# Will this change to a Trainium2 kernel pass its check?

The kernel runs 4 model parts in a row (falcon, t5enc, olmo, t5dec) on the 8 cores of one Trainium2 chip. It is written with Tile and Bass and kept as a source tree under src/, which a build step joins into one file. The check builds it, runs it in the instruction-level simulator with the race detector on, and compares the outputs with a reference. The source before the change passes.

## The change

~~~diff
--- a/src/common/products.py
+++ b/src/common/products.py
@@ -10,6 +10,9 @@
     return inst
 def onto_columns(w, x, m, ks=range(KD)):
     return ((w[:, k, m * P : (m + 1) * P], x[:, k, :]) for k in ks)
+def onto_every(w, x, n, j, ks=range(KD)):
+    w = w[:].rearrange("p k (q n) -> p k n q", n=n)
+    return ((w[:, k, j, :], x[:, k, :]) for k in ks)
 def onto_tokens(x, w, ks=range(KD)):
     return ((x[:, k, :], w[:, k, :]) for k in ks)
 def keep_warm(layer, bank, n):
--- a/src/olmo/layer.py
+++ b/src/olmo/layer.py
@@ -28,15 +28,16 @@
         self.sc, self.pr, self.pn, self.pts, self.x2ps, self.yn = {}, {}, {}, {}, {}, {}
         self.gu, self.fs, self.own_ss, self.gu_fresh, self.ys = {}, {}, {}, set(), []
     def load_first(self, behind):
+        self.stream(qkv_loads(self), behind=behind, in_flight=IN_FLIGHT, name="olmo_qkv")
+    def load_more(self, behind):
         self.stream(small_loads(self), together=True, name="olmo_small")
-        self.stream(qkv_loads(self), behind=behind, in_flight=IN_FLIGHT, name="olmo_qkv")
+        self.stream(o_load(self), behind=behind, name="olmo_o")
         make_matrices(self)
-    def load_more(self, behind):
-        self.stream(o_load(self), behind=behind, name="olmo_o")
     @contextmanager
-    def exchange(self):
+    def exchange(self, also, slots):
         landing_tiles(self)
-        with self.block(SLOTS):
+        self.lands(*also)
+        with self.block(SLOTS + slots):
             name_slots(self.ex)
             yield
     def qkv(self, x):
@@ -64,8 +65,8 @@
         send_statistics(self, 6)
         project(self, v[0], "w_v", 0, range(4, KD))
         evacuate(self, "act", self.v[0][:], v[0][:])
-    def attention(self):
-        self.keep_warm(4, 0)
+    def attention(self, fill):
+        fill(0, 7)
         qk_scales(self, 6)
         self.gate_up = gate_up_loads(self)
         self.stream(self.gate_up[:GATE_UP_EARLY], behind=self.ex.arrived["ssq"], name="olmo_gate_up")
@@ -105,19 +106,25 @@
         probs_T(self, 1, (4, 5))
         mix_heads(self, 1, (6, 7))
         make_late_matrices(self)
-    def output_projection(self):
+    def output_projection(self, fill):
         x_part(self, 0, (0, 1, 2, 3))
-        self.keep_warm(11, 7)
+        fill(1, 6)
         o_project(self, 0, (4, 5))
-        self.keep_warm(3, 6)
+        self.keep_warm(3, 7)
         o_project(self, 1, (4, 5))
-        loads = [*self.gate_up[GATE_UP_EARLY:], *down_loads(self)]
-        self.stream(loads, behind=self.ex.arrived["y0"], in_flight=IN_FLIGHT, name="olmo_down")
-        x_part(self, 1, (6, 7, 4, 5))
-        keep_warm_in(self, self.x2ps[1, 0][:], 14)
-    def hidden(self, load_next):
+        x_part(self, 1, (6, 7))
+        fill(2, 5)
+        self.down_loads = down_loads(self)
+        loads = [*self.gate_up[GATE_UP_EARLY:], *self.down_loads[:2]]
+        self.stream(loads, behind=self.ex.arrived["y0"], in_flight=IN_FLIGHT, name="olmo_gate_up2")
+        x_part(self, 1, (4,), first=2)
+        keep_warm_in(self, self.x2ps[1, 0][:], 3)
+    def hidden(self, store_late, load_next):
         y_norm(self, 0)
         y_parts(self, 0)
+        x_part(self, 1, (5,), first=3)
+        store_late()
+        self.stream(self.down_loads[2:], name="olmo_down")
         early, late = range(0, 4), range(4, 8)
         gate_up_open(self, early)
         gate_up(self, early, range(0, 2), slice(0, P))
--- a/src/olmo/oproj.py
+++ b/src/olmo/oproj.py
@@ -19,8 +19,8 @@
         times(s, yb[:, d], ps[1 - c][:], s.ga[:, d])
     s.ys.append(ys)
     s.ex.gather(f"y{i}", s.y_all[i][:], ys[:], **COLUMNS)
-def x_part(s, i, banks):
-    for q, b in enumerate(banks):
+def x_part(s, i, banks, first=0):
+    for q, b in enumerate(banks, first):
         ps = s.x2ps[i, q] = s.bank(b, [P, 4, P], F32, "x2")
         cuts = [divmod(4 * q + j, 2) for j in range(4)]
         blocks = [s.x[i][:, r * CW + h : (r + 1) * CW : 2] for r, h in cuts]
--- a/src/olmo/plan.py
+++ b/src/olmo/plan.py
@@ -13,16 +13,17 @@
     "y_all0": 48, "y_all1": 52.0625, "y_own0": 56.125, "y_own1": 56.65625, "ssq_all": 57.1875,
     "xT": 58, **{f"{name}{i}": 66 + 4 * i + n for n, name in enumerate(TABLES) for i in range(NT)},
     "wd0": 58, "wd1": 66, "wd2": 172, "wd3": 180,
-    "grow": 87, "gm8": 88.5, "ang4": 89, "comb": 90, "rep8": 90.53125, "sel4": 90.78125,
-    "wo": 96, "late": 96, "sums": 100,
-    **{f"w{name}{n}": 104 + 8 * n + 4 * j for n in range(6) for j, name in enumerate("gu")}, "wg6": 152, "wu6": 76,
+    "grow": 76, "gm8": 77.5, "ang4": 78, "comb": 79, "rep8": 79.53125, "sel4": 79.78125,
+    "wo": 86, "late": 96, "sums": 100,
+    **{f"w{name}{n}": at + 4 * j for n, at in enumerate((116, 124, 132, 140, 96, 104)) for j, name in enumerate("gu")},
+    "wg6": 148, "wu6": 156,
 }
 SHELVES = ((0, 20), (74, 76))
 PLAN = Plan(PLACES, SHELVES)
 BEHIND = {"y0": "ssq", "part0": "mix0", "part1": "mix1", "x": "ssq", ("rows", 1): "y1"}
 SLOTS = 7
 IN_FLIGHT = 4
-GATE_UP_EARLY = 2
+GATE_UP_EARLY = 6
 def name_slots(ex):
     for name in ("ssq", "mix0", "mix1", "y1"):
         ex.slot(name)
--- a/src/schedule.py
+++ b/src/schedule.py
@@ -6,6 +6,7 @@
 from src.t5dec.layer import Decoder
 from src.t5enc.config import input_shard_spec as spec_t5enc
 from src.t5enc.layer import Encoder
+from src.t5enc.plan import LATE_SLOTS
 LAYERS = {
     "falcon": (Falcon, spec_falcon),
     "t5enc": (Encoder, spec_t5enc),
@@ -32,15 +33,16 @@
             t5enc.attention()
         with stage("t5enc.feed_forward"):
             x = t5enc.feed_forward(load_next=olmo.load_first, load_more=olmo.load_more)
-    with olmo.exchange():
+    late_rows = lambda n, bank: t5enc.late_rows(olmo.ex, n, bank)
+    with olmo.exchange(t5enc.late_landings(), LATE_SLOTS):
         with stage("olmo.qkv"):
             olmo.qkv(x)
         with stage("olmo.attention"):
-            olmo.attention()
+            olmo.attention(late_rows)
         with stage("olmo.output_projection"):
-            olmo.output_projection()
+            olmo.output_projection(late_rows)
         with stage("olmo.hidden"):
-            olmo.hidden(load_next=t5dec.load_first)
+            olmo.hidden(store_late=t5enc.store_late_rows, load_next=t5dec.load_first)
         with stage("olmo.down_product"):
             olmo.down_product(load_more=t5dec.load_more)
         with stage("olmo.final_rows"):
--- a/src/t5dec/plan.py
+++ b/src/t5dec/plan.py
@@ -11,7 +11,7 @@
     **{f"{name}{n}": 177.5 + 0.5 * (3 * n + i) for n in range(5) for i, name in enumerate(("gs", "gl", "us"))},
     **{f"mem{n}": 136 + 4 * n for n in range(OWN_TILES)}, "wg2": 136, "wu2": 141, "wg3": 146, "wu3": 151,
     **{f"wd{n}": 156 + 2.5 * n for n in range(4)},
-    "g_a_row": 160, "g_c_row": 84, "g_m_row": 84.5,
+    "g_a_row": 76, "g_c_row": 84, "g_m_row": 84.5,
     "mix1_all": 0, "u1_all": 4, "mix2_all": 8, "u2_all": 12, "outg": 16, "hid_all": 74,
     "kT": 28, "hT": 40, "v": 44,
 }
--- a/src/t5enc/config.py
+++ b/src/t5enc/config.py
@@ -32,6 +32,7 @@
     A8 M3 A9 N4 P10 Y3 P11 X1 M4 A10 A11 F0.0 N5 O2 O3 M5
 """
 FEED_FORWARD = """
-    F0.1 X2 F0.2 F0.3 X3 O4 O5 X4 F0.4 X5 I0 G1 G2 G3 D0 D1 W0 G4 W1 G5 L0 D2 W2 D3 D4 W3 D5 W4 L1 W5
+    F0.1 X2 F0.2 F0.3 X3 O4 O5 X4 F0.4 X5 I0 G1 G2 G3 D0 D1 W0 L0 G4 W1 G5 L1 D2 W2 D3 W3
 """
+LATE_ROWS = ((4, 0, 256), (5, 0, 128), (5, 128, 256))
 
--- a/src/t5enc/ffn.py
+++ b/src/t5enc/ffn.py
@@ -2,16 +2,17 @@
 from src.common.handover import rows_to_owners
 from src.common.hw import CW, P, tokens
 from src.common.order import let_sync_see
-from src.common.products import accumulate, evacuate, gelu, onto_tokens, times, times_rows
+from src.common.products import accumulate, evacuate, gelu, onto_every, onto_tokens, times, times_rows
 from src.common.sections import gated_section
 from src.t5enc.config import HANDED, NF, NT
 from src.t5enc.oproj import ffn_columns
-from src.t5enc.plan import N_GU, hid_view, mix_view, out_view, slots, ssq_group, xy_view
+from src.t5enc.plan import LATE, N_GU, N_OUT, hid_view, mix_view, out_view, slots, ssq_group, xy_view
 from src.t5enc.qkv import two_halves
 def hidden_products(e, i, j, bank):
     xy, halves = slots(xy_view(e, i)), two_halves(bank)
-    e.project(halves[:, 0:1], e.w_g, xy, (j,))
-    return e.project(halves[:, 1:2], e.w_u, xy, (j,))
+    for n, w in enumerate((e.w_g, e.w_u)):
+        last = e.products(halves[:, n, :], onto_every(w, xy, NF, j))
+    return last
 def scale_hidden(e, i, j, bank):
     return times_rows(e, two_halves(e.gu[j % N_GU]), two_halves(bank), e.rb2[i % 2][:])
 def gelu_tile(e, j):
@@ -47,10 +48,8 @@
     e.spread("hid", i, hid_view(e, i), e.hid[i % N_GU][:])
     e.nc.gpsimd.nop()
     e.ex.covered(e.arrive("hid", i, [hid_view(e, i)]), ("hid", i))
-def down(e, i, lo, hi):
-    if i >= HANDED + 2 and lo == 0:
-        e.ex.settle("rows")
-    bank = e.next_bank()
+def down(e, i, lo, hi, bank=None):
+    bank = bank or e.next_bank()
     for m in range(lo // P, hi // P):
         residual = [(e.xyraw[:, m, tokens(i)], e.consts.ident[:])]
         e.products(bank[:, tokens(m)], residual, first=m == lo // P, last=False, skip_group_check=True)
@@ -59,21 +58,23 @@
         e, bank[:, lo:hi], hidden, first=False, each=lambda product: e.ex.covered(product, ("hid", i)),
         skip_group_check=True,
     )
-    evacuate(e, "act", e.outp[i % 2][:, lo:hi], bank[:, lo:hi])
-def send_out(e, i, lo, hi):
-    src = e.outp[i % 2][:, lo:hi]
+    evacuate(e, "act", e.outp[i % N_OUT][:, lo:hi], bank[:, lo:hi])
+def send_out(e, i, lo, hi, ex=None):
+    src = e.outp[i % N_OUT][:, lo:hi]
     if i < HANDED:
         e.spread("out", i, out_view(e, i)[:, :, lo:hi], src)
         rows_to_owners(e.ex, ("own", i), e.own_rows[:, i, :], src)
         return
-    e.ex.to_rank0(("rows", i), out_view(e, i), [(slice(lo, hi), src)], own=True, settle="rows", last=hi == CW)
+    ex = ex or e.ex
+    ex.to_rank0(("rows", i), out_view(e, i), [(slice(lo, hi), src)], own=True, settle="rows", last=hi == CW)
 def store_out(e, i):
     if i < HANDED:
         e.arrive("out", i, [out_view(e, i)], hold=True)
     e.store(e.out[i * P : (i + 1) * P, :], flat(out_view(e, i)))
     if i == NT - 1:
         return
-    seen = [hid_view(e, n) for n in ((i,) if i < NT - 2 else (i, i + 1))] + [out_view(e, i)]
+    seen = [] if i in LATE else [hid_view(e, i)]
+    seen.append(out_view(e, i))
     if i == 0:
         seen += [mix_view(e, n) for n in range(NT)] + [t[:] for t in (*e.xy, *e.ssq)]
     let_sync_see(e, seen, one_by_one=True)
--- a/src/t5enc/layer.py
+++ b/src/t5enc/layer.py
@@ -3,18 +3,18 @@
 from src.common.exchange import COLUMNS
 from src.common.handover import Handed, own_columns
 from src.common.hw import CW, F32, KD, P, tokens
-from src.common.order import reload_arithmetic, run
+from src.common.order import let_sync_see, reload_arithmetic, run
 from src.common.products import keep_warm
 from src.common.program import Layer
 from src.common.sections import GATED, Steps
 from src.common.softmax import exponents
 from src.t5enc.attention import attend, normalize, scores, send_mix, softmax, transpose_p
-from src.t5enc.config import ATTENTION, DH, FEED_FORWARD, HANDED, HAND_OVER, NF, NT, START
+from src.t5enc.config import ATTENTION, DH, FEED_FORWARD, HANDED, HAND_OVER, LATE_ROWS, NF, NT, START
 from src.t5enc.ffn import down, ffn_unit, ffn_up, send_hid, send_out, store_out
 from src.t5enc.oproj import ffn_columns, ffn_row, ffn_row_on_pool, ffn_stats, project_o, residual_t, send_xy
 from src.t5enc.plan import (
-    O_BANK, PLAN, PT_BANKS, RINGS, SCRATCH, SLOTS, S_BANKS, XT_O, attention_tiles, bias_loads, down_loads,
-    exchange_tiles, first_tiles, gain_loads, mix_view, out_view, qkv_loads, up_loads,
+    HID, LATE, O_BANK, PLAN, PT_BANKS, RINGS, SCRATCH, SLOTS, S_BANKS, ZONE, attention_tiles, bias_loads, down_loads,
+    exchange_tiles, first_tiles, gain_loads, hid_view, mix_view, out_view, qkv_loads, up_loads,
 )
 from src.t5enc.qkv import first_k, project_qk, project_v, row_broadcast, row_stats, scale_qk, transpose_x
 class Encoder(Layer):
@@ -44,7 +44,7 @@
         exchange_tiles(self)
         self._late_constants()
     def exchange(self):
-        self.lands(self.zone[:, 0 : XT_O // 2], self.scratch[:, SCRATCH // 2 - 16 :])
+        self.lands(self.late_zone[:, 0 : HID], self.zone[:, ZONE // 2 - 16 :], self.scratch[:, SCRATCH // 2 - 16 :])
         self.lands(*self.xy, *self.ssq, self.own_rows)
         return self.block(SLOTS)
     def attention(self):
@@ -62,6 +62,18 @@
         self.use_banks("feed_forward", banks)
         run(FEED_FORWARD, steps)
         return Handed([out_view(self, i) for i in range(HANDED)], own=self.own_rows)
+    def late_landings(self):
+        return [out_view(self, i) for i in LATE]
+    def late_rows(self, ex, n, bank):
+        i, lo, hi = LATE_ROWS[n]
+        with self.nc.named_scope("t5enc.late_rows"):
+            down(self, i, lo, hi, self.bank(bank))
+            send_out(self, i, lo, hi, ex)
+        if n == len(LATE_ROWS) - 1:
+            let_sync_see(self, [hid_view(self, i) for i in LATE], one_by_one=True)
+    def store_late_rows(self):
+        for i in LATE:
+            store_out(self, i)
     def _constants(self):
         nc = self.nc
         self.consts.make_late()
@@ -146,11 +158,10 @@
             else:
                 reload_arithmetic(self, self.colf[:, 0:1])
         def dn(i):
-            for cols in [(0, CW)] if i < NT - 1 else [(0, P), (P, CW)]:
-                down(self, i, *cols)
-                send_out(self, i, *cols)
+            down(self, i, 0, CW)
+            send_out(self, i, 0, CW)
         def load_down(_):
             self.stream(down_loads(self), behind=self.ex.arrived["xy", NT - 2], name="t5enc_down")
-        load = lambda n: self.load_next[n](self.ex.arrived["hid", NT - 1])
+        load = lambda n: self.load_next[n](self.ex.arrived["out", 0])
         return {"F": up, "G": unit, "D": dn, "W": lambda i: store_out(self, i), "L": load, "I": load_down}
 
--- a/src/t5enc/plan.py
+++ b/src/t5enc/plan.py
@@ -8,10 +8,11 @@
 N_GU = 3
 SSQ_GROUPS = ((0,), (1,), (2, 3), (4, 5))
 N_HID = 4
+N_OUT = 4
 PLACES = {
     **{f"xy{i}": 32 + 4 * i for i in range(NT)},
     "w_k": 92, "w_q": 100, "w_v": 108, "w_d": 96, "ssq_in0": 92, "ssq_in1": 92.5, "ssq_in2": 93, "ssq_in3": 94,
-    "zone": 116, "scratch": 164,
+    "zone": 116, "late_zone": 140.03125, "scratch": 164,
     "w_u": 0, "kt": 20, "qt": 23, "rb": 26, "xs": 29, "w_g": 56,
     **{f"bias{h}": 76 + 2.75 * h for h in range(HEADS)},
     "junk": 87, "mixq0": 87, "mixq1": 87.5, "mixt0": 88, "mixt1": 88.5,
@@ -19,26 +20,30 @@
     "w_o": 188, "v": 196, "xres": 199.0625, "own_rows": 204.5,
     **{f"gu{n}": 76 + 0.5 * n for n in range(N_GU)}, **{f"gl{n}": 77.5 + 0.25 * n for n in range(N_GU)},
     **{f"rb2_{n}": 78.25 + 0.5 * n for n in range(2)}, **{f"hid{n}": 79.25 + 1.25 * n for n in range(N_GU)},
-    **{f"outp{n}": 83 + 0.5 * n for n in range(2)}, **{f"sst{n}": 84 + 0.5 * n for n in range(2)},
+    "outp0": 83, "outp1": 83.5, "outp2": 85, "outp3": 85.5, **{f"sst{n}": 84 + 0.5 * n for n in range(2)},
 }
 SHELVES = ((202.0625, 204.5),)
 PLAN = Plan(PLACES, SHELVES)
 RINGS = dict(start=(3, 4, 5, 6, 7, 0, 1, 2), attention=(3,), hand_over=(4, 5, 6, 7, 3), feed_forward=range(8))
 PT_BANKS, O_BANK, S_BANKS = (0, 1), 2, (4, 6)
-ZONE, MIX_O, XT_O, HID_O, XYRAW_O = 48 * KB, 0, 8 * KB, (24 * KB, 34 * KB, 0, 10 * KB), 44 * KB
+ZONE, LATE_ZONE, HID, XYRAW_O = 24 * KB + 32, 23 * KB, 10 * KB, 20 * KB
 SN_O = OUT_O = 0
 PB_O = SN_O + N_SN * T * 4
 PT_O = PB_O + N_PB * T * 2
 SCRATCH = PT_O + N_PT * T * 2
-SLOTS = 4 * NT + len(SSQ_GROUPS) + HANDED + 1
+LATE = (NT - 2, NT - 1)
+SLOTS = 4 * NT - len(LATE) + len(SSQ_GROUPS) + HANDED + 1
+LATE_SLOTS = len(LATE) + 1
 def slots(landed):
     return flat(landed).rearrange("p (k t) -> p k t", t=P)
 def mix_view(e, i):
-    return view(e.zone, MIX_O + 4096 * i, [8, 2 * P])
+    zone, at = (e.late_zone, HID * i) if i < 2 else (e.zone, 4 * KB * (i - 2))
+    return view(zone, at, [8, 2 * P])
 def xy_view(e, i):
     return e.xy[i][:].rearrange("p (r c) -> p r c", r=8)
 def hid_view(e, i):
-    return view(e.zone, HID_O[i % N_HID], [8, NF * P])
+    late, n = i % N_HID < 2, i % 2
+    return view(e.late_zone if late else e.zone, HID * n, [8, NF * P])
 def out_view(e, i):
     return view(e.scratch, OUT_O + 4096 * i, [8, CW])
 def ssq_group(i):
@@ -52,9 +57,8 @@
     e.tile("g_a", [P, KD])
     e.tile("g_m", [P, 2])
 def attention_tiles(e):
-    e.tile("zone", [P, ZONE // 2])
-    e.tile("scratch", [P, SCRATCH // 2])
-    e.xt, e.xyraw = view(e.zone, XT_O, [KD, T]), view(e.zone, XYRAW_O, [2, T])
+    e.make(dict(zone=[ZONE // 2], late_zone=[LATE_ZONE // 2], scratch=[SCRATCH // 2]))
+    e.xt, e.xyraw = view(e.zone, 0, [KD, T]), view(e.late_zone, XYRAW_O, [2, T])
     e.bias = e.numbered("bias", HEADS, [P, STRIP])
     e.make(dict(
         junk=[D], xs=[NT, CW], qt=[2, T], kt=[2, T], v=[NT, HEADS, DH + 1], xres=[2, T], w_o=[KD, CW], w_g=[KD, FC],
@@ -74,7 +78,7 @@
     e.tile("w_d", [P, 8 * NF, CW])
     e.gu, e.gl = e.numbered("gu", N_GU, [P, 2 * P]), e.numbered("gl", N_GU, [P, P])
     e.rb2 = e.numbered("rb2_", 2, [P, P], F32)
-    e.hid, e.outp = e.numbered("hid", N_GU, [P, NF * P]), e.numbered("outp", 2, [P, CW])
+    e.hid, e.outp = e.numbered("hid", N_GU, [P, NF * P]), e.numbered("outp", N_OUT, [P, CW])
     e.sst = e.numbered("sst", 2, [P, 8 * 32])
     e.tile("own_rows", [P, HANDED, CW])
 def gain_loads(e):
@@ -93,5 +97,6 @@
             loads += in_cuts(t, by_tile(e.ins[name][:, :]), [cut])
     return loads
 def down_loads(e):
-    return in_cuts(e.w_d, by_tile(e.ins["w_down"][:, :]), ((0, 20), (20, 40)))
+    src, dst = e.ins["w_down"].rearrange("(r p j) n -> p r j n", p=P, j=NF), e.w_d[:].rearrange("p (r j) n -> p r j n", j=NF)
+    return [Load(e.w_d, src[:, lo : lo + 4], dst[:, lo : lo + 4]) for lo in (0, 4)]
 
~~~

## Review

The diff splits the old zone of t5enc into zone and late_zone, and holds two late row tiles over into the olmo block. The question for this look is how src/t5enc/plan.py places these tiles and the tiles beside them, and how large each tile is.

~~~text
$ cat -n src/t5enc/plan.py | sed -n '1,80p'
1	from concourse import bass
2	from src.common.arena import KB, Plan, flat, view
3	from src.common.hw import CW, D, F32, KD, P
4	from src.common.stream import Load, by_partition, by_tile, in_cuts
5	from src.t5enc.config import DH, FC, HANDED, HEADS, NB, NF, NT, STRIP, T
6	N_SN, N_PB, N_PT = 2, 4, 8
7	N_XY = 3
8	N_GU = 3
9	SSQ_GROUPS = ((0,), (1,), (2, 3), (4, 5))
10	N_HID = 4
11	PLACES = {
12	    **{f"xy{i}": 32 + 4 * i for i in range(NT)},
13	    "w_k": 92, "w_q": 100, "w_v": 108, "w_d": 96, "ssq_in0": 92, "ssq_in1": 92.5, "ssq_in2": 93, "ssq_in3": 94,
14	    "zone": 116, "scratch": 164,
15	    "w_u": 0, "kt": 20, "qt": 23, "rb": 26, "xs": 29, "w_g": 56,
16	    **{f"bias{h}": 76 + 2.75 * h for h in range(HEADS)},
17	    "junk": 87, "mixq0": 87, "mixq1": 87.5, "mixt0": 88, "mixt1": 88.5,
18	    "xyp0": 89, "xyp1": 89.5, "xyp2": 90, "sq0": 90.5, "sq1": 91, "sq2": 91.5,
19	    "w_o": 188, "v": 196, "xres": 199.0625, "own_rows": 204.5,
20	    **{f"gu{n}": 76 + 0.5 * n for n in range(N_GU)}, **{f"gl{n}": 77.5 + 0.25 * n for n in range(N_GU)},
21	    **{f"rb2_{n}": 78.25 + 0.5 * n for n in range(2)}, **{f"hid{n}": 79.25 + 1.25 * n for n in range(N_GU)},
22	    **{f"outp{n}": 83 + 0.5 * n for n in range(2)}, **{f"sst{n}": 84 + 0.5 * n for n in range(2)},
23	}
24	SHELVES = ((202.0625, 204.5),)
25	PLAN = Plan(PLACES, SHELVES)
26	RINGS = dict(start=(3, 4, 5, 6, 7, 0, 1, 2), attention=(3,), hand_over=(4, 5, 6, 7, 3), feed_forward=range(8))
27	PT_BANKS, O_BANK, S_BANKS = (0, 1), 2, (4, 6)
28	ZONE, MIX_O, XT_O, HID_O, XYRAW_O = 48 * KB, 0, 8 * KB, (24 * KB, 34 * KB, 0, 10 * KB), 44 * KB
29	SN_O = OUT_O = 0
30	PB_O = SN_O + N_SN * T * 4
31	PT_O = PB_O + N_PB * T * 2
32	SCRATCH = PT_O + N_PT * T * 2
33	SLOTS = 4 * NT + len(SSQ_GROUPS) + HANDED + 1
34	def slots(landed):
35	    return flat(landed).rearrange("p (k t) -> p k t", t=P)
36	def mix_view(e, i):
37	    return view(e.zone, MIX_O + 4096 * i, [8, 2 * P])
38	def xy_view(e, i):
39	    return e.xy[i][:].rearrange("p (r c) -> p r c", r=8)
40	def hid_view(e, i):
41	    return view(e.zone, HID_O[i % N_HID], [8, NF * P])
42	def out_view(e, i):
43	    return view(e.scratch, OUT_O + 4096 * i, [8, CW])
44	def ssq_group(i):
45	    return next(n for n, group in enumerate(SSQ_GROUPS) if i in group)
46	def ssq_view(e, i):
47	    n = ssq_group(i)
48	    view = e.ssq[n][:].rearrange("p (r k c) -> p r k c", r=8, c=32)
49	    return view[:, :, SSQ_GROUPS[n].index(i), :]
50	def first_tiles(e):
51	    e.w_qkv = e.tiles(("w_q", "w_k", "w_v"), [P, KD, CW])
52	    e.tile("g_a", [P, KD])
53	    e.tile("g_m", [P, 2])
54	def attention_tiles(e):
55	    e.tile("zone", [P, ZONE // 2])
56	    e.tile("scratch", [P, SCRATCH // 2])
57	    e.xt, e.xyraw = view(e.zone, XT_O, [KD, T]), view(e.zone, XYRAW_O, [2, T])
58	    e.bias = e.numbered("bias", HEADS, [P, STRIP])
59	    e.make(dict(
60	        junk=[D], xs=[NT, CW], qt=[2, T], kt=[2, T], v=[NT, HEADS, DH + 1], xres=[2, T], w_o=[KD, CW], w_g=[KD, FC],
61	        w_u=[KD, FC], flip=[P], split=[2 * NT], split2=[2 * NT],
62	    ))
63	    e.make(dict(
64	        rb=[T], colf=[32], rowf=[32], g_af=[KD], ssx=[NT], rstd=[NT], ssq2=[8 * NT], rstd2=[NT], nmax=[2 * 2 * NT],
65	        rinv=[NT * HEADS],
66	    ), F32)
67	    e.ssqcol = e.numbered("ssqcol", 2, [P, 32])
68	    e.ssqrow = [e.tile(f"ssqrow{n}", [P, 32 * len(group)]) for n, group in enumerate(SSQ_GROUPS)]
69	def exchange_tiles(e):
70	    e.xy = e.numbered("xy", NT, [P, 16 * P])
71	    e.ssq = [e.tile(f"ssq_in{n}", [P, 8 * 32 * len(group)]) for n, group in enumerate(SSQ_GROUPS)]
72	    e.mixq, e.mixt = e.numbered("mixq", 2, [P, CW]), e.numbered("mixt", 2, [P, 2 * P])
73	    e.xyp, e.sq = e.numbered("xyp", N_XY, [P, 2 * P]), e.numbered("sq", N_XY, [P, 2 * P])
74	    e.tile("w_d", [P, 8 * NF, CW])
75	    e.gu, e.gl = e.numbered("gu", N_GU, [P, 2 * P]), e.numbered("gl", N_GU, [P, P])
76	    e.rb2 = e.numbered("rb2_", 2, [P, P], F32)
77	    e.hid, e.outp = e.numbered("hid", N_GU, [P, NF * P]), e.numbered("outp", 2, [P, CW])
78	    e.sst = e.numbered("sst", 2, [P, 8 * 32])
79	    e.tile("own_rows", [P, HANDED, CW])
80	def gain_loads(e):
~~~

Lines 11 to 43 give the byte places: the old zone holds mix tiles from 0, xt from 8 KB and hid at 24, 34, 0 and 10 KB; the new views lay hid0 on mix0, hid1 on mix1 and hid2 on mix2 to mix4. The look follows from the FFN hunks: what do send_hid, down, send_out and store_out in src/t5enc/ffn.py wait for?

~~~text
$ cat -n src/t5enc/ffn.py | sed -n '1,80p'
1	from src.common.arena import flat
2	from src.common.handover import rows_to_owners
3	from src.common.hw import CW, P, tokens
4	from src.common.order import let_sync_see
5	from src.common.products import accumulate, evacuate, gelu, onto_tokens, times, times_rows
6	from src.common.sections import gated_section
7	from src.t5enc.config import HANDED, NF, NT
8	from src.t5enc.oproj import ffn_columns
9	from src.t5enc.plan import N_GU, hid_view, mix_view, out_view, slots, ssq_group, xy_view
10	from src.t5enc.qkv import two_halves
11	def hidden_products(e, i, j, bank):
12	    xy, halves = slots(xy_view(e, i)), two_halves(bank)
13	    e.project(halves[:, 0:1], e.w_g, xy, (j,))
14	    return e.project(halves[:, 1:2], e.w_u, xy, (j,))
15	def scale_hidden(e, i, j, bank):
16	    return times_rows(e, two_halves(e.gu[j % N_GU]), two_halves(bank), e.rb2[i % 2][:])
17	def gelu_tile(e, j):
18	    return gelu(e, e.gl[j % N_GU][:], e.gu[j % N_GU][:, 0:P])
19	def multiply(e, i, j):
20	    out = e.hid[i % N_GU][:, tokens(j)]
21	    return times(e, out, e.gl[j % N_GU][:], e.gu[j % N_GU][:, P : 2 * P])
22	def ffn_up(e, i, j):
23	    bank = e.next_bank()
24	    hidden_products(e, i, j, bank)
25	    def activate():
26	        scale_hidden(e, i, j, bank)
27	        gelu_tile(e, j)
28	    return activate, lambda: multiply(e, i, j)
29	def ffn_unit(e, i):
30	    banks, rb2, s = [e.next_bank() for _ in range(NF)], e.rb2[i % 2], e.ffn_steps
31	    done = {
32	        s.at("products", NF): [e.w_g, e.w_u, e.xy[i]],
33	        s.at("scaled", NF): [*banks, rb2],
34	        s.at("gated", NF): [],
35	        s.at("multiplied", NF): [*e.gu, *e.gl, e.hid[i % N_GU]],
36	    }
37	    hooks = {}
38	    if i + 1 < NT:
39	        done[s.at("multiplied", 3)] = [e.ssq[ssq_group(i + 1)], e.sst[(i + 1) % 2]]
40	        hooks[3] = lambda: ffn_columns(e, i + 1)
41	    gated_section(
42	        e, s, NF, done, products=lambda j: hidden_products(e, i, j, banks[j]),
43	        scale=lambda j: scale_hidden(e, i, j, banks[j]), gate=lambda j: gelu_tile(e, j),
44	        multiply=lambda j: multiply(e, i, j), buffers=N_GU, lag=1, hooks=hooks,
45	    )
46	def send_hid(e, i):
47	    e.spread("hid", i, hid_view(e, i), e.hid[i % N_GU][:])
48	    e.nc.gpsimd.nop()
49	    e.ex.covered(e.arrive("hid", i, [hid_view(e, i)]), ("hid", i))
50	def down(e, i, lo, hi):
51	    if i >= HANDED + 2 and lo == 0:
52	        e.ex.settle("rows")
53	    bank = e.next_bank()
54	    for m in range(lo // P, hi // P):
55	        residual = [(e.xyraw[:, m, tokens(i)], e.consts.ident[:])]
56	        e.products(bank[:, tokens(m)], residual, first=m == lo // P, last=False, skip_group_check=True)
57	    hidden = onto_tokens(slots(hid_view(e, i)), e.w_d[:, :, lo:hi], range(8 * NF))
58	    accumulate(
59	        e, bank[:, lo:hi], hidden, first=False, each=lambda product: e.ex.covered(product, ("hid", i)),
60	        skip_group_check=True,
61	    )
62	    evacuate(e, "act", e.outp[i % 2][:, lo:hi], bank[:, lo:hi])
63	def send_out(e, i, lo, hi):
64	    src = e.outp[i % 2][:, lo:hi]
65	    if i < HANDED:
66	        e.spread("out", i, out_view(e, i)[:, :, lo:hi], src)
67	        rows_to_owners(e.ex, ("own", i), e.own_rows[:, i, :], src)
68	        return
69	    e.ex.to_rank0(("rows", i), out_view(e, i), [(slice(lo, hi), src)], own=True, settle="rows", last=hi == CW)
70	def store_out(e, i):
71	    if i < HANDED:
72	        e.arrive("out", i, [out_view(e, i)], hold=True)
73	    e.store(e.out[i * P : (i + 1) * P, :], flat(out_view(e, i)))
74	    if i == NT - 1:
75	        return
76	    seen = [hid_view(e, n) for n in ((i,) if i < NT - 2 else (i, i + 1))] + [out_view(e, i)]
77	    if i == 0:
78	        seen += [mix_view(e, n) for n in range(NT)] + [t[:] for t in (*e.xy, *e.ssq)]
79	    let_sync_see(e, seen, one_by_one=True)
~~~

The layer hunks of the diff lead to src/t5enc/layer.py, since it calls the functions whose tiles now move: the question is in which order the attention, hand-over and feed-forward steps run, where the landings are declared, and on which banks.

~~~text
$ cat -n src/t5enc/layer.py | sed -n '20,98p'
20	class Encoder(Layer):
21	    def __init__(self, program, ins, out):
22	        super().__init__(program, ins, out, PLAN)
23	        self.ffn_steps = Steps(self.tc, "ffn", GATED)
24	    def use_banks(self, phase, tiles=None):
25	        tiles = tiles or {n: self.bank(n) for n in range(8) if n in RINGS[phase]}
26	        self.next_bank = Ring(tiles[n] for n in RINGS[phase]).next
27	    def spread(self, kind, i, dst, src):
28	        self.ex.broadcast((kind, i), dst, src, **COLUMNS)
29	    def arrive(self, kind, i, tiles, hold=False):
30	        return self.ex.arrive((kind, i), tiles, hold=hold)
31	    def load_first(self):
32	        first_tiles(self)
33	        with self.nc.allow_non_contiguous_dma(reason="256 gains, 2 per partition"):
34	            self.stream(gain_loads(self), together=True, name="t5enc_gains")
35	        self.stream(qkv_loads(self), name="t5enc_qkv")
36	    def start(self, x):
37	        self.x = x.tiles
38	        attention_tiles(self)
39	        self.use_banks("start")
40	        self._constants()
41	        exponents(self, self.junk[:, 0:1], self.consts.ident[:, 0:1])
42	        self.stream([*bias_loads(self), *up_loads(self)], name="t5enc_up")
43	        run(START, self._start_steps())
44	        exchange_tiles(self)
45	        self._late_constants()
46	    def exchange(self):
47	        self.lands(self.zone[:, 0 : XT_O // 2], self.scratch[:, SCRATCH // 2 - 16 :])
48	        self.lands(*self.xy, *self.ssq, self.own_rows)
49	        return self.block(SLOTS)
50	    def attention(self):
51	        self.pt_bank, self.o_bank = [self.bank(n) for n in PT_BANKS], self.bank(O_BANK)
52	        self.use_banks("attention")
53	        self.s = [self.bank(n, (P, 1024)) for n in S_BANKS]
54	        run(ATTENTION, self._attention_steps())
55	    def feed_forward(self, load_next, load_more):
56	        self.load_next = (load_next, load_more)
57	        banks = [self.bank(n) for n in range(8)]
58	        self.pt_bank, self.o_bank = [banks[n] for n in PT_BANKS], banks[O_BANK]
59	        steps = self._attention_steps() | self._feed_forward_steps()
60	        self.use_banks("hand_over", banks)
61	        run(HAND_OVER, steps)
62	        self.use_banks("feed_forward", banks)
63	        run(FEED_FORWARD, steps)
64	        return Handed([out_view(self, i) for i in range(HANDED)], own=self.own_rows)
65	    def _constants(self):
66	        nc = self.nc
67	        self.consts.make_late()
68	        for col in (*self.ssqcol, self.colf):
69	            nc.vector.memset(col[:], 0.0)
70	        nc.vector.memset(self.v[:, :, :, DH : DH + 1], 1.0)
71	        nc.vector.tensor_copy(self.g_af[:], self.g_a[:])
72	    def _late_constants(self):
73	        nc = self.nc
74	        for i in range(NT):
75	            own_columns(self, "gpsimd", self.xs[:, i, :], self.x[i])
76	        for ssq in self.ssq:
77	            nc.gpsimd.memset(ssq[:], 0.0)
78	        zero_one(self, self.flip, base=1 - P, pattern=[[1, P]], step=1)
79	    def _start_steps(self):
80	        evacs, first = [], []
81	        def project_k(i):
82	            if i == 0:
83	                first.extend(self.next_bank() for _ in range(2))
84	                first_k(self, first, 0, KD // 2)
85	            elif i == 1:
86	                first_k(self, first, KD // 2, KD)
87	                evacs.extend(lambda n=n, bank=bank: scale_qk(self, 1, n, bank) for n, bank in enumerate(first))
88	            else:
89	                evacs.append(project_qk(self, 1, i))
90	        return {
91	            "B": lambda n: keep_warm(self, view(self.next_bank(), 0, [4, P], F32), n),
92	            "T": lambda i: transpose_x(self, i),
93	            "U": lambda i: row_stats(self, i),
94	            "R": lambda i: row_broadcast(self, self.split[:, 2 * i : 2 * i + 2], self.rb[:, tokens(i)]),
95	            "K": project_k,
96	            "E": lambda i: evacs.pop(0)(),
97	            "Q": lambda i: project_qk(self, 0, i)(),
98	            "V": lambda b: project_v(self, b)(),
~~~

store_out lines 70 to 79 show the sync engine being made to see tiles, and _late_constants lines 72 to 78 touch no zone. The hazards are late hid4, hid5, xyraw and w_d shared with olmo tiles, mix and hid landings crossing, and the slots. From the olmo plan hunk: where do the olmo tiles lie and how large are they?

~~~text
$ cat -n src/olmo/plan.py | sed -n '1,80p'
1	from src.common.arena import Plan, flat
2	from src.common.constants import mark, zero_one
3	from src.common.hw import ALU, CW, D, F32, KD, N_CORES, P
4	from src.common.stream import Load, by_tile, weight
5	from src.olmo.config import F, FT, H, NT, T, YW
6	TABLES = ("ca_q", "sa_q", "ca_k", "sa_k")
7	PLACES = {
8	    "w_q0": 20, "w_q1": 24, "w_k0": 28, "w_k1": 188, "w_v0": 192, "w_v1": 196,
9	    "prob0": 20, "prob1": 21, "qh0": 23, "kh0": 23.5, "qh1": 24, "kh1": 24.5,
10	    "x2T": 20, **{f"hT{m}": 28 + m / 2 for m in range(FT)}, "yn0": 188, "yn1": 192,
11	    **{f"part{i}_{n}": 188 + 4 * i + n for i in range(NT) for n in range(4)},
12	    "mix_all0": 32, "mix_all1": 36, "part_all0": 40, **{f"part_all1_{n}": 44 + n for n in range(4)},
13	    "y_all0": 48, "y_all1": 52.0625, "y_own0": 56.125, "y_own1": 56.65625, "ssq_all": 57.1875,
14	    "xT": 58, **{f"{name}{i}": 66 + 4 * i + n for n, name in enumerate(TABLES) for i in range(NT)},
15	    "wd0": 58, "wd1": 66, "wd2": 172, "wd3": 180,
16	    "grow": 87, "gm8": 88.5, "ang4": 89, "comb": 90, "rep8": 90.53125, "sel4": 90.78125,
17	    "wo": 96, "late": 96, "sums": 100,
18	    **{f"w{name}{n}": 104 + 8 * n + 4 * j for n in range(6) for j, name in enumerate("gu")}, "wg6": 152, "wu6": 76,
19	}
20	SHELVES = ((0, 20), (74, 76))
21	PLAN = Plan(PLACES, SHELVES)
22	BEHIND = {"y0": "ssq", "part0": "mix0", "part1": "mix1", "x": "ssq", ("rows", 1): "y1"}
23	SLOTS = 7
24	IN_FLIGHT = 4
25	GATE_UP_EARLY = 2
26	def name_slots(ex):
27	    for name in ("ssq", "mix0", "mix1", "y1"):
28	        ex.slot(name)
29	    for name, before in BEHIND.items():
30	        ex.share(name, before)
31	def landing_tiles(s):
32	    s.lands(s.tile("ssq_all", [4 * N_CORES, P], F32))
33	    s.mix_all = s.lands(*s.numbered("mix_all", NT, [P, N_CORES, H, P]))
34	    s.y_all = s.lands(*s.numbered("y_all", NT, [P, N_CORES, YW], F32))
35	    s.y_own = s.lands(*s.numbered("y_own", NT, [P, YW], F32))
36	    s.lands(s.tile("part_all0", [P, N_CORES, CW]))
37	    s.part_all1 = s.lands(*s.numbered("part_all1_", 4, [P, 512]))
38	    s.x_next, s.rows1 = flat(s.mix_all[0]), flat(s.mix_all[1], keep=2)
39	def attention_tiles(s):
40	    s.make(dict(stat=[4], rsc=[4]), F32)
41	    s.make(dict(xT=[KD, T], qT=[H, T], kT=[H, T]))
42	    s.v, s.sm = s.numbered("v", NT, [P, CW]), s.numbered("sm", NT, [P, 8], F32)
43	    s.qr, s.kr = s.numbered("qr", NT, [P, CW], F32), s.numbered("kr", NT, [P, CW], F32)
44	def small_loads(s):
45	    ins = s.ins
46	    grow, ang = s.tile("grow", [1, 3, CW]), s.tile("ang4", [64, 2, 4, 64])
47	    rows = [Load(grow, ins[m][:].unsqueeze(0), grow[:, j, :]) for j, m in enumerate(("g_qn", "g_kn", "g_a2"))]
48	    rows.append(Load(s.tile("gm8", [8, CW]), ins["g_m2"].rearrange("(b c) -> b c", b=8)))
49	    angles = lambda m: ins[m].rearrange("(a b) e -> a b e", b=4)
50	    return rows + [Load(ang, angles(m), ang[:, j, :, :]) for j, m in enumerate(("cos", "sin"))]
51	def qkv_loads(s):
52	    s.w, loads = {}, []
53	    for m in ("w_q", "w_k", "w_v"):
54	        src, s.w[m] = s.ins[m].rearrange("(h p k) n -> h p k n", p=P, k=8), {}
55	        for h in range(2):
56	            t = s.tile(f"{m}{h}", [P, 8, CW])
57	            loads.append(Load(t, src[h]))
58	            s.w[m] |= {8 * h + k: t[:, k, :] for k in range(8)}
59	    return loads
60	def o_load(s):
61	    return [weight(s, "wo", [P, KD, CW], "w_o", by_tile)]
62	def gate_up_loads(s):
63	    s.wgu, s.wgu_tile, loads = {}, {}, []
64	    views = [s.ins[m].rearrange("(r p i) n -> p r i n", p=P, i=2) for m in ("w_gate", "w_up")]
65	    cuts = (0, 1, 2, 3, 4, 5, 6, 8)
66	    for lo, hi in zip(cuts, cuts[1:]):
67	        for j in range(2):
68	            t = s.tile(f"w{'gu'[j]}{lo}", [P, hi - lo, 2, F])
69	            loads.append(Load(t, views[j][:, lo:hi, :, :]))
70	            for r in range(lo, hi):
71	                s.wgu[j, r], s.wgu_tile[j, r] = t[:, r - lo, :, :], t
72	    return loads
73	def down_loads(s):
74	    s.wd = s.numbered("wd", 4, [P, 2, D])
75	    src = by_tile(s.ins["w_down"][:, :])
76	    return [Load(s.wd[q], src[:, 2 * q : 2 * q + 2, :]) for q in range(4)]
77	def make_matrices(s):
78	    zero_one(s, s.tile("comb", [64, 260]), base=3, pattern=[[-1, 260]], step=4)
79	    zero_one(s, s.tile("rep8", [8, P]), base=0, pattern=[[0, 16], [-1, 8]], step=1)
80	    each = [dict(base=-4 * r, pattern=[[-1, 4]], step=1) for r in range(N_CORES)]
~~~

The diff's olmo/layer.py hunks insert the late rows into the attention and the output projection, with hidden and the loads reordered. The question is which banks, tiles and loads of olmo are live at those points.

~~~text
$ cat -n src/olmo/layer.py | sed -n '24,103p'
24	)
25	class Olmo(Layer):
26	    def __init__(self, program, ins, out):
27	        super().__init__(program, ins, out, PLAN)
28	        self.sc, self.pr, self.pn, self.pts, self.x2ps, self.yn = {}, {}, {}, {}, {}, {}
29	        self.gu, self.fs, self.own_ss, self.gu_fresh, self.ys = {}, {}, {}, set(), []
30	    def load_first(self, behind):
31	        self.stream(small_loads(self), together=True, name="olmo_small")
32	        self.stream(qkv_loads(self), behind=behind, in_flight=IN_FLIGHT, name="olmo_qkv")
33	        make_matrices(self)
34	    def load_more(self, behind):
35	        self.stream(o_load(self), behind=behind, name="olmo_o")
36	    @contextmanager
37	    def exchange(self):
38	        landing_tiles(self)
39	        with self.block(SLOTS):
40	            name_slots(self.ex)
41	            yield
42	    def qkv(self, x):
43	        self.x, self.xown = x.tiles, x.own
44	        attention_tiles(self)
45	        self.nc.scalar.preload_act_table_set("natural_log_exp_and_others")
46	        transpose_x(self, 0, (4, 5, 6, 7))
47	        q0 = self.bank(0, [P, CW], F32, "q0")
48	        project(self, q0, "w_q", 0, range(0, 8))
49	        spread_angles(self, 3)
50	        spread_gains(self, 1)
51	        gain_rows(self, 7)
52	        transpose_x(self, 1, (4, 5, 6, 7))
53	        v = self.vps = [self.bank(4 + i, [P, CW], F32, f"v{i}") for i in range(NT)]
54	        project(self, q0, "w_q", 0, range(8, KD))
55	        sum_squares(self, q0, 0, 0)
56	        for i in range(NT):
57	            rope_tables(self, i, "q", self.gq)
58	            rope_tables(self, i, "k", self.gk)
59	        rotate(self, q0, "q", 0, self.qr[0])
60	        project_rotate(self, 1, 0, 2)
61	        project_rotate(self, 0, 1, 1)
62	        project_rotate(self, 1, 1, 3)
63	        project(self, v[0], "w_v", 0, range(0, 4))
64	        send_statistics(self, 6)
65	        project(self, v[0], "w_v", 0, range(4, KD))
66	        evacuate(self, "act", self.v[0][:], v[0][:])
67	    def attention(self):
68	        self.keep_warm(4, 0)
69	        qk_scales(self, 6)
70	        self.gate_up = gate_up_loads(self)
71	        self.stream(self.gate_up[:GATE_UP_EARLY], behind=self.ex.arrived["ssq"], name="olmo_gate_up")
72	        for i in range(NT):
73	            scale_keys(self, i)
74	        for i in range(NT):
75	            scale_queries(self, i)
76	        open_scores(self, 0, (2, 3))
77	        project(self, self.vps[1], "w_v", 1, range(0, 5))
78	        heads_T(self, self.kh0, self.kT, 0, 0, "dve")
79	        heads_T(self, self.qh0, self.qT, 0, 1, "act")
80	        heads_T(self, self.kh1, self.kT, 1, 4, "dve")
81	        heads_T(self, self.qh1, self.qT, 1, 7, "act")
82	        scores(self, 0)
83	        open_scores(self, 1, (6, 0))
84	        scores(self, 1)
85	        row_max(self, 0, 0)
86	        row_max(self, 0, 1)
87	        exponents(self, 0, 0)
88	        exponents(self, 0, 1)
89	        row_max(self, 1, 0)
90	        project(self, self.vps[1], "w_v", 1, range(5, 11))
91	        self.keep_warm(1, 1)
92	        normalize(self, 0, 0)
93	        normalize(self, 0, 1)
94	        exponents(self, 1, 0)
95	        row_max(self, 1, 1)
96	        exponents(self, 1, 1)
97	        probs_T(self, 0, (4, 1))
98	        mix_heads(self, 0, (2, 3))
99	        project(self, self.vps[1], "w_v", 1, range(11, KD))
100	        evacuate(self, "act", self.v[1][:], self.vps[1][:])
101	        self.tile("x2T", [P, KD, T])
102	        self.keep_warm(1, 0)
103	        normalize(self, 1, 0)
~~~

The diff passes LATE_SLOTS to olmo.exchange and an exchange object to the late rows, so gather, arrive, settle and to_rank0 of the exchange decide the semaphore counts. The question is how slots are named, waited on and reused in src/common/exchange.py.

~~~text
$ cat -n src/common/exchange.py | sed -n '1,80p'
1	from contextlib import contextmanager
2	from concourse import bass
3	from src.common.arena import flat
4	from src.common.hw import ENG, N_CORES, WHOLE_CHIP
5	from src.common.routes import arms, engines_to, mask_of
6	COLUMNS = dict(repeat="R p f -> S p R f")
7	ROWS = dict(repeat="R p f -> S (R p) f")
8	SPREAD = dict(repeat="R (i j) f -> S (R i) (j f)", sizes={"i": 16, "j": 8})
9	TO_OWNERS = dict(rearrange="R (S t) c -> S (t R) c")
10	class Group:
11	    def __init__(self, slot):
12	        self.slot, self.due, self.sources = slot, [0] * N_CORES, [[] for _ in range(N_CORES)]
13	class Exchange:
14	    def __init__(self, tc, cc, number):
15	        self.tc, self.nc, self.cc, self.number = tc, tc.nc, cc, number
16	        self._free, self._slots, self._groups, self._due = iter(cc.sems), {}, {}, {}
17	        self.arrived = {}
18	    def slot(self, name):
19	        if name not in self._slots:
20	            self._slots[name] = next(self._free)
21	        return self._slots[name]
22	    def share(self, name, other):
23	        self._slots[name] = self._slots[other]
24	    def _owe(self, name, counts):
25	        due = self._due.setdefault(name, [0] * N_CORES)
26	        for rank, count in counts:
27	            due[rank] += count
28	    def _group(self, name):
29	        if name not in self._groups:
30	            self._groups[name] = Group(self.slot(("settle", name)))
31	        return self._groups[name]
32	    def _key(self, name):
33	        return f"sent{self.number}" + ("" if name is None else f".{name}")
34	    def covered(self, inst, name=None):
35	        reason = "the arrivals cover this core's own block"
36	        self.tc.declare_no_dep(inst.ins, group=self._key(name), reason=reason)
37	        return inst
38	    def broadcast(self, name, dst, src, *, settle=None, **pattern):
39	        group = self._group(settle) if settle else None
40	        count = self.cc.remote_dma_broadcast_einops(
41	            dst, src, remote_sem=self.slot(name), local_sem=group and group.slot, **pattern
42	        )
43	        self._owe(name, [(rank, count) for rank in range(N_CORES)])
44	        for rank in range(N_CORES) if group else ():
45	            group.due[rank] += self.nc.gpsimd.remote_dma_broadcast_local_sem_inc
46	            group.sources[rank].append(src)
47	        for key in (self._key(None), self._key(name)):
48	            self.tc.add_to_no_dep_group(key, self.cc.last_trigger.ins)
49	    def gather(self, name, dst, src, *, settle=None, **pattern):
50	        self.broadcast(name, dst, src, settle=settle, **pattern)
51	        self.arrive(name, [dst])
52	    def _post(self, arm, name, moves, group):
53	        to = [[(*arm.to(rank, engines), dst) for rank, dst in dsts] for engines, _, dsts in moves]
54	        local = group and group.slot
55	        if len(moves) == 1 and len(to[0]) == 1:
56	            (engines, src, _), [[(pnc, rid, dst)]] = moves[0], to
57	            return self.cc.remote_dma(
58	                dst, src, remote_sem=self.slot(name), local_sem=local, pid=pnc, routing_id=rid,
59	                dma_engine_mask=mask_of(engines),
60	            )
61	        return self.cc.remote_dma_fused(
62	            [
63	                bass.RemoteDMATransfer(
64	                    dma_engine_mask=mask_of(engines), srcs=[src],
65	                    dsts=[bass.Dst(dst, rid=rid, pnc=pnc, write_sem=self.slot(name).sem) for pnc, rid, dst in dsts],
66	                )
67	                for (engines, src, _), dsts in zip(moves, to)
68	            ],
69	            local_sem=local,
70	        )
71	    def send(self, name, plan, *, settle=None, apart=False):
72	        group = self._group(settle) if settle else None
73	        plans = [plan(rank) for rank in range(N_CORES)]
74	        for rank, moves in enumerate(plans):
75	            used = [e for lane, _, _ in moves for e in lane]
76	            assert len(used) == len({*used}), (rank, used)
77	            for lane, src, dsts in moves:
78	                self._owe(name, [(to, len(lane)) for to, _ in dsts])
79	                if group:
80	                    group.due[rank] += len(lane)
~~~

Lines 28 to 31 of exchange.py give one settle group per name, and the diff sends the rows on olmo's exchange object. Old wo (8 KB from 96) and late share a place. From the diff's to_rank0 call: when do settle, arrive and to_rank0 wait, and can two users share a group?

~~~text
$ cat -n src/common/exchange.py | sed -n '81,160p'
81	                    group.sources[rank].append(src)
82	        for arm in arms(self.tc):
83	            if plans[arm.rank]:
84	                sent = self._post(arm, name, plans[arm.rank], group)
85	                if apart:
86	                    self.tc.declare_no_dep(sent.ins, group=self._key(None), reason="it shares no bytes with them")
87	    def deliver(self, name, plan, tiles, **how):
88	        self.send(name, plan, **how)
89	        self.arrive(name, tiles)
90	    def arrive(self, name, tiles, *, rank=None, hold=False):
91	        due = self._due[name]
92	        if rank is None:
93	            assert len({*due}) == 1 and due[0], (name, due)
94	        count = due[rank or 0]
95	        marker = self.cc.wait_inc(self.slot(name), count, acquire=[t[:] for t in tiles], block_collective=hold)
96	        if rank is None:
97	            del self._due[name]
98	        self.arrived[name] = marker
99	        return marker
100	    def settle(self, name):
101	        group = self._groups[name]
102	        due, sources = group.due, group.sources
103	        group.due, group.sources = [0] * N_CORES, [[] for _ in range(N_CORES)]
104	        if len({*due}) == 1:
105	            every = []
106	            for ap in (ap for one in sources for ap in one):
107	                if not any(ap is one for one in every):
108	                    every.append(ap)
109	            if due[0]:
110	                self.cc.wait_inc(group.slot, due[0], acquire_for_writing=every, block_collective=True)
111	            return
112	        for arm in arms(self.tc):
113	            if due[arm.rank]:
114	                self.cc.wait_inc(
115	                    group.slot, due[arm.rank], acquire_for_writing=sources[arm.rank], block_collective=True
116	                )
117	    def to_rank0(
118	        self, name, tile, pieces, cuts=((0, N_CORES),), *, store=None, own=False, lanes=None, settle=None,
119	        engines=(ENG.Pool,), last=True,
120	    ):
121	        slot_of = {rank: (name, n) for n, (lo, hi) in enumerate(cuts) for rank in range(lo, hi)}
122	        lanes = lanes or [engines_to(rank, 0) for rank in range(N_CORES)]
123	        group = self._group(settle) if settle else None
124	        senders = range(0 if own else 1, N_CORES)
125	        for rank in senders:
126	            self._owe(slot_of[rank], [(0, len(pieces) * len(lanes[rank]))])
127	            for _, src in pieces if group else ():
128	                group.due[rank] += len(lanes[rank])
129	                group.sources[rank].append(src)
130	        for arm in arms(self.tc, engines):
131	            for cols, src in pieces if arm.rank in senders else ():
132	                move = (lanes[arm.rank], src, [(0, tile[:, arm.rank, cols])])
133	                self._post(arm, slot_of[arm.rank], [move], group)
134	            for n, (lo, hi) in enumerate(cuts) if arm.rank == 0 and last else ():
135	                if any(self._due.get((name, n), ())):
136	                    self.arrive((name, n), [tile[:, lo:hi, :]], rank=0)
137	                if store:
138	                    store(lo, hi)
139	        for n in range(len(cuts)) if last else ():
140	            self._due.pop((name, n), None)
141	    def close(self):
142	        for name in self._groups:
143	            self.settle(name)
144	        assert not self._due, f"never awaited: {self._due}"
145	        assert next(self._free, None) is None, "more slots than names"
146	@contextmanager
147	def opened(program, slots, landings):
148	    tc = program.tc
149	    program.blocks += 1
150	    with tc.collective(replica_groups=WHOLE_CHIP, sems=slots, shared_outs=[t[:] for t in landings]) as cc:
151	        ex = Exchange(tc, cc, program.blocks)
152	        yield ex
153	        ex.close()
154	def gather_slots(ex, name, dst, src, settle=None):
155	    ex.gather(name, flat(dst), flat(src), settle=settle, **SPREAD)
~~~

The diff moves or shares late, sums, wo, wd, wg and the settle group, so their makers and users decide both the place conflicts and the counts. The question is where these names, the step strings of t5enc and the lands and block helpers appear in src.

~~~text
$ grep -rnE '"late"|"sums"|"sel4"|settle=|\.settle\(|def (lands|block|in_cuts|weight|load_weight|let_sync_see|to_rank0|rows_to_owners|store|stream|bank|project|make_late_matrices|by_tile|keep_warm_in)\b|class Load|A11|^    [A-Z][0-9]|x_next|rows1|g_a_row|g_[cm]_row' src
src/common/products.py:19:def keep_warm_in(layer, bank, n):
src/common/handover.py:8:def columns_to_all(ex, name, dst, src, settle=None):
src/common/handover.py:9:    ex.gather(name, dst, src, settle=settle, **COLUMNS)
src/common/handover.py:12:def rows_to_owners(ex, name, dst, src):
src/common/arena.py:21:    def bank(self, index, shape=(P, 512), dtype=F32, name="bank"):
src/common/arena.py:66:    def bank(self, key, shape=(P, 512), dtype=F32, name=None):
src/common/stream.py:5:class Load:
src/common/stream.py:10:def by_tile(src):
src/common/stream.py:12:def weight(layer, name, shape, src, rows=by_partition, cut=None):
src/common/stream.py:15:def in_cuts(tile, src, cuts):
src/common/order.py:9:def let_sync_see(layer, aps, one_by_one=False):
src/common/exchange.py:38:    def broadcast(self, name, dst, src, *, settle=None, **pattern):
src/common/exchange.py:49:    def gather(self, name, dst, src, *, settle=None, **pattern):
src/common/exchange.py:50:        self.broadcast(name, dst, src, settle=settle, **pattern)
src/common/exchange.py:71:    def send(self, name, plan, *, settle=None, apart=False):
src/common/exchange.py:117:    def to_rank0(
src/common/exchange.py:118:        self, name, tile, pieces, cuts=((0, N_CORES),), *, store=None, own=False, lanes=None, settle=None,
src/common/exchange.py:143:            self.settle(name)
src/common/exchange.py:154:def gather_slots(ex, name, dst, src, settle=None):
src/common/exchange.py:155:    ex.gather(name, flat(dst), flat(src), settle=settle, **SPREAD)
src/common/program.py:47:    def lands(self, *tiles):
src/common/program.py:50:    def bank(self, key, shape=(P, 512), dtype=F32, name=None):
src/common/program.py:56:    def project(self, out, w, x, columns=(0, 1), **how):
src/common/program.py:69:    def store(self, dst, src):
src/common/program.py:72:    def block(self, slots):
src/common/planner.py:119:        return self.op(name, {"pool": (0.1, lambda: self.ex.settle(group))}, [wait], prio, scope=name)
src/t5dec/self_attention.py:108:    gather_slots(st.ex, "mix1", st.mix1_all, mix, settle="mix1")
src/t5dec/layer.py:42:        self.ex.settle("mix1")
src/t5dec/layer.py:45:        self.ex.settle("shared")
src/t5dec/layer.py:65:        send_square_sums(self, "o", sq, 4, "q1", self.rows1)
src/t5dec/plan.py:14:    "g_a_row": 160, "g_c_row": 84, "g_m_row": 84.5,
src/t5dec/plan.py:24:    st.tiles(("rows1", "rows2"), [N_CORES, T], F32)
src/t5dec/plan.py:25:    st.arriving = st.lands(st.mix1_all, st.u1_all, st.u2_all, st.mix2_all, st.hid_all, st.rows1, st.rows2)
src/t5dec/memory.py:16:        st.ex.send(f"mem{n}", lambda rank: [(ALL_ENGINES, src, [(rank ^ 1, dst)])], settle="shared", apart=True)
src/t5dec/ffn.py:66:    def store(lo, hi):
src/t5dec/cross_attention.py:18:            st.products(out, [(st.rows1[:, half(a)], ones)], first=a == 0, last=a == 1)
src/olmo/layer.py:134:            self.ex.broadcast("part0", self.y_own[i][:], self.ys[i][:], settle="part", **TO_OWNERS)
src/olmo/layer.py:137:        self.tile("late", [P, 4, CW], F32)
src/olmo/layer.py:164:        rows_to_all(self.ex, "x", self.x_next, rows0[:])
src/olmo/layer.py:165:        self.ex.settle("part")
(76 lines in all)
~~~

Lines 141 to 145 require each slot to be named: dropping the rows uses and their settle slot in t5enc could leave one slot too many; HANDED decides it. A second hazard is hid2 over unread mix4. What are HANDED, the step strings and the late-used sizes?

~~~text
$ grep -rnE 'HANDED.*= |^    .*\b[A-Z][0-9]+ [A-Z][0-9]+ [A-Z]|ex\.(gather|slot|to_rank0|settle)\(|spread\("|arrive\("|tiles?\("(comb|rep8|sel4|late|sums|hid_all|g_a_row)|"g_a_row"|hid_all =|let_sync_see\(' src
src/common/handover.py:9:    ex.gather(name, dst, src, settle=settle, **COLUMNS)
src/common/handover.py:11:    ex.gather(name, dst, src, **SPREAD)
src/common/handover.py:13:    ex.gather(name, dst, src, **TO_OWNERS)
src/common/order.py:9:def let_sync_see(layer, aps, one_by_one=False):
src/common/exchange.py:155:    ex.gather(name, flat(dst), flat(src), settle=settle, **SPREAD)
src/common/norms.py:30:    layer.ex.gather(name, landing[:], row[:], **ROWS)
src/common/planner.py:119:        return self.op(name, {"pool": (0.1, lambda: self.ex.settle(group))}, [wait], prio, scope=name)
src/t5dec/layer.py:42:        self.ex.settle("mix1")
src/t5dec/layer.py:45:        self.ex.settle("shared")
src/t5dec/plan.py:14:    "g_a_row": 160, "g_c_row": 84, "g_m_row": 84.5,
src/t5dec/ffn.py:61:    let_sync_see(st, [t[:] for t in (*weights, *st.arriving, st.wcv, st.wco)])
src/t5dec/ffn.py:69:    st.ex.to_rank0("out", st.outg, pieces, ((0, 4), (4, 8)), store=store, own=True, engines=(ENG.Pool, ENG.SP))
src/olmo/layer.py:137:        self.tile("late", [P, 4, CW], F32)
src/olmo/layer.py:144:        self.ex.arrive("part0", [*self.y_own, self.part_all0])
src/olmo/layer.py:151:        self.ex.arrive("part1", self.part_all1[:3])
src/olmo/layer.py:157:        self.ex.arrive("part13", self.part_all1[3:])
src/olmo/layer.py:165:        self.ex.settle("part")
src/olmo/final.py:19:    half = s.tile("sums", [P, 4, CW], F32)
src/olmo/final.py:49:    s.ex.to_rank0("rows", s.rows1, pieces, cuts, store=store, engines=(ENG.Pool, ENG.SP))
src/olmo/plan.py:28:        ex.slot(name)
src/olmo/plan.py:78:    zero_one(s, s.tile("comb", [64, 260]), base=3, pattern=[[-1, 260]], step=4)
src/olmo/plan.py:79:    zero_one(s, s.tile("rep8", [8, P]), base=0, pattern=[[0, 16], [-1, 8]], step=1)
src/olmo/plan.py:81:    zero_one(s, s.tile("sel4", [4 * N_CORES, 4], F32), *each)
src/olmo/attention.py:58:    s.ex.gather(f"mix{i}", flat(s.mix_all[i], keep=2), flat(mt), **COLUMNS)
src/olmo/oproj.py:21:    s.ex.gather(f"y{i}", s.y_all[i][:], ys[:], **COLUMNS)
src/falcon/config.py:12:HANDED = 3
src/falcon/output.py:23:        send = lambda: k.ex.to_rank0(("out", lo), tile[:, :, cut], pieces, ((1, 8),), lanes=lanes, settle="all")
src/falcon/qkv.py:116:        send = lambda: k.ex.gather(tag, into[:], flat(own), settle=tag, **COLUMNS)
src/t5enc/config.py:10:HANDED = 2
src/t5enc/config.py:24:    B1 T0 U0 B1 T1 U1 B1 K0 T2 R0 K1 E0 R1 U2 E1 T3 K2 R2 E2 U3 T4 K3 R3 U4 E3 T5 K4 R4 K5 E4 U5
src/t5enc/config.py:25:    R5 E5 Q0 V0
src/t5enc/config.py:28:    S0 Q2 S1 Q1 P0 V5 S2 V1 P1 V4 S3 V3 P2 S4 V2 P3 S5 A0 Q3 A1 N0 P4 M0 A2 P5 S6 Q4 S7 A3 N1
src/t5enc/config.py:29:    Q5 P6 M1 S8 A4 Y0 P7 A5 S9 N2 O0 P8 A6 X0 S10 H1 A7 M2 N3 P9 S11 O1
src/t5enc/config.py:32:    A8 M3 A9 N4 P10 Y3 P11 X1 M4 A10 A11 F0.0 N5 O2 O3 M5
src/t5enc/config.py:35:    F0.1 X2 F0.2 F0.3 X3 O4 O5 X4 F0.4 X5 I0 G1 G2 G3 D0 D1 W0 G4 W1 G5 L0 D2 W2 D3 D4 W3 D5 W4 L1 W5
src/t5enc/layer.py:110:            "H": lambda i: self.arrive("mix", i, [mix_view(self, i)], hold=True),
src/t5enc/layer.py:142:                self.arrive("xy", NT - 1, [self.xy[NT - 1]], hold=True)
src/t5enc/attention.py:44:    e.spread("mix", i, mix_view(e, i), e.mixt[i % 2][:])
src/t5enc/attention.py:46:        e.arrive("mix", i, [mix_view(e, i)])
src/t5enc/ffn.py:47:    e.spread("hid", i, hid_view(e, i), e.hid[i % N_GU][:])
(51 lines in all)
~~~

This look follows the t5dec hunk that moves g_a_row from 160 to 76: which t5dec tiles lie at or reach 76, how large are they, and which olmo tiles would share those bytes?

~~~text
$ cat -n src/t5dec/plan.py | sed -n '1,70p'
1	from src.common.arena import Plan
2	from src.common.hw import CW, D, F32, KD, N_CORES, P
3	from src.common.stream import Load, as_row, weight
4	from src.t5dec.config import FL, HALF, KF, OWN_TILES, RT, S, T
5	PLACES = {
6	    "wq": 104, "wk": 112, "wv": 120, "wck": 128,
7	    "wg0": 104, "wu0": 109, "wg1": 114, "wu1": 119, **{f"cs_p{n}": 124 + 2 * n for n in range(4)},
8	    "cs_pT0": 132, "cs_pT1": 134,
9	    "wcv": 20, "wo": 87, "wcq": 58, "wco": 66, "wd4": 87, "wd5": 89.5, "cs_pT2": 60, "cs_pT3": 62,
10	    **{f"memT{n}": 172 + 4 * n for n in range(RT)}, "wd6": 172, "wd7": 174.5,
11	    **{f"{name}{n}": 177.5 + 0.5 * (3 * n + i) for n in range(5) for i, name in enumerate(("gs", "gl", "us"))},
12	    **{f"mem{n}": 136 + 4 * n for n in range(OWN_TILES)}, "wg2": 136, "wu2": 141, "wg3": 146, "wu3": 151,
13	    **{f"wd{n}": 156 + 2.5 * n for n in range(4)},
14	    "g_a_row": 160, "g_c_row": 84, "g_m_row": 84.5,
15	    "mix1_all": 0, "u1_all": 4, "mix2_all": 8, "u2_all": 12, "outg": 16, "hid_all": 74,
16	    "kT": 28, "hT": 40, "v": 44,
17	}
18	SHELVES = ((48, 58), (166, 172), (96, 104))
19	PLAN = Plan(PLACES, SHELVES, dict(units=(1, 0)))
20	SLOTS = 3 + 4 + 1 + 5 + 4 + 2 + 2
21	def landing_tiles(st):
22	    slots = [KD, T]
23	    st.make(dict(mix1_all=slots, u1_all=slots, u2_all=slots, mix2_all=[2, KD, HALF], hid_all=[KF, T]))
24	    st.tiles(("rows1", "rows2"), [N_CORES, T], F32)
25	    st.arriving = st.lands(st.mix1_all, st.u1_all, st.u2_all, st.mix2_all, st.hid_all, st.rows1, st.rows2)
26	    st.lands(*st.memT[OWN_TILES:], st.tile("outg", [P, N_CORES, CW]))
27	def attention_tiles(st):
28	    st.memT = st.numbered("memT", RT, [P, KD, P])
29	    st.make(dict(xs=[CW], kT=[2, S], v=[RT, CW]))
30	def row(st, name, n):
31	    return [as_row(st.tile(f"{name}_row", [1, n]), st.ins[name][:])]
32	def square(st, name):
33	    return [weight(st, name, [P, KD, CW], name[0] + "_" + name[1:])]
34	def memory(st, n):
35	    return [Load(st.tile(f"mem{n}", [P, D]), st.ins["mem"][P * n : P * n + P, :])]
36	def gate_up(st, n):
37	    cut = slice(4 * n, 4 * n + 4)
38	    parts = (("wg", "w_gate"), ("wu", "w_up"))
39	    return [weight(st, f"{t}{n}", [P, 4, FL], src, cut=cut) for t, src in parts]
40	def down(st, parts):
41	    return [weight(st, f"wd{n}", [P, 5, CW], "w_down", cut=slice(5 * n, 5 * n + 5)) for n in parts]
42	def first_loads(st):
43	    return row(st, "g_a", D) + memory(st, 0) + square(st, "wck") + square(st, "wq")
44	def key_value_loads(st):
45	    return square(st, "wk") + square(st, "wv")
46	def more_loads(st):
47	    loads = memory(st, 1) + memory(st, 2) + row(st, "g_c", CW) + row(st, "g_m", CW) + square(st, "wcv")
48	    return loads + memory(st, 3) + square(st, "wo") + square(st, "wcq")
~~~

HANDED is 2, so rows 2 and 3 keep the settle slot and 31 drops to 29 on both sides; X5 stands before G2, though arrival order of xy stays partly unread. From the diff, g_a_row at 76 lies on olmo's gain and matrix tiles, and hid_all starts at 74: who reads them, and when?

~~~text
$ grep -rnE '\.(grow|gm8|ang4|comb|rep8|sel4|gain8|late)\b|g_a_row|\["g_a"\]|as_row|def (make_late_matrices|spread_|gain_rows|y_norm|y_parts|load_first|load_more|final_rows)|first_loads|landing_tiles\(|t5dec\.|KF =|make_late_matrices\(|spread_gains\(|\bH1\b.*:|load_next\(|load_more\(|\.exchange\(' src
src/schedule.py:5:from src.t5dec.config import input_shard_spec as spec_t5dec
src/schedule.py:6:from src.t5dec.layer import Decoder
src/schedule.py:30:    with t5enc.exchange():
src/schedule.py:35:    with olmo.exchange():
src/schedule.py:43:            olmo.hidden(load_next=t5dec.load_first)
src/schedule.py:45:            olmo.down_product(load_more=t5dec.load_more)
src/schedule.py:47:            x = olmo.final_rows(begin_next=t5dec.begin)
src/schedule.py:48:    with t5dec.exchange():
src/schedule.py:49:        with stage("t5dec.self_attention"):
src/schedule.py:50:            t5dec.self_attention(x)
src/schedule.py:51:        with stage("t5dec.cross_attention"):
src/schedule.py:52:            x2 = t5dec.cross_attention()
src/schedule.py:53:        with stage("t5dec.feed_forward"):
src/schedule.py:54:            t5dec.feed_forward(x2)
src/common/stream.py:17:def as_row(tile, src):
src/t5dec/self_attention.py:7:from src.t5dec.config import EPS, HL, T
src/t5dec/config.py:8:KF = FF // P
src/t5dec/layer.py:6:from src.t5dec.config import (
src/t5dec/layer.py:9:from src.t5dec.cross_attention import cross_attention
src/t5dec/layer.py:10:from src.t5dec.ffn import hidden_tiles, output, slots_part
src/t5dec/layer.py:11:from src.t5dec.memory import memory_units, share_tiles
src/t5dec/layer.py:12:from src.t5dec.plan import (
src/t5dec/layer.py:13:    PLAN, SLOTS, attention_tiles, down, first_loads, gate_up, key_value_loads, landing_tiles, more_loads, square,
src/t5dec/layer.py:15:from src.t5dec.project import gained, project_residual, residual_by_token, send_square_sums
src/t5dec/layer.py:16:from src.t5dec.self_attention import gains, self_attention
src/t5dec/layer.py:21:    def load_first(self):
src/t5dec/layer.py:22:        self.stream(first_loads(self), desc=BUSY, name="t5dec_first")
src/t5dec/layer.py:23:    def load_more(self, behind):
src/t5dec/layer.py:32:        landing_tiles(self)
src/t5dec/project.py:4:from src.t5dec.config import EPS, T
src/t5dec/plan.py:3:from src.common.stream import Load, as_row, weight
src/t5dec/plan.py:4:from src.t5dec.config import FL, HALF, KF, OWN_TILES, RT, S, T
src/t5dec/plan.py:14:    "g_a_row": 160, "g_c_row": 84, "g_m_row": 84.5,
src/t5dec/plan.py:21:def landing_tiles(st):
src/t5dec/plan.py:31:    return [as_row(st.tile(f"{name}_row", [1, n]), st.ins[name][:])]
src/t5dec/plan.py:42:def first_loads(st):
src/t5dec/memory.py:5:from src.t5dec.config import OWN_TILES
src/t5dec/memory.py:6:from src.t5dec.self_attention import gains, own_x_columns
src/t5dec/ffn.py:7:from src.t5dec.config import T
src/t5dec/ffn.py:8:from src.t5dec.project import token_inv_rms
(67 lines in all)
~~~

t5dec/layer.py line 22 streams g_a_row in load_first, and schedule.py line 47 begins t5dec in olmo.final_rows before the exchange of line 48; the olmo readers were cut off. Which olmo lines read gm8, ang4, comb, rep8 and sel4, and where is load_next called against them?

~~~text
$ grep -rnE '\.(grow|gm8|ang4|comb|rep8|sel4)\b|load_next|load_more|make_late_matrices|def (make_late|make_matrices|spread_|gain_rows|gains|y_norm|y_parts|x_part|qk_scales|hidden|down_product|final_rows)|x_part\(|y_norm\(|y_parts\(|gate_up_open\(|s\.bank\(' src/olmo
src/olmo/layer.py:19:    make_late_matrices, make_matrices, name_slots, o_load, qkv_loads, small_loads,
src/olmo/layer.py:34:    def load_more(self, behind):
src/olmo/layer.py:107:        make_late_matrices(self)
src/olmo/layer.py:109:        x_part(self, 0, (0, 1, 2, 3))
src/olmo/layer.py:116:        x_part(self, 1, (6, 7, 4, 5))
src/olmo/layer.py:118:    def hidden(self, load_next):
src/olmo/layer.py:119:        y_norm(self, 0)
src/olmo/layer.py:120:        y_parts(self, 0)
src/olmo/layer.py:122:        gate_up_open(self, early)
src/olmo/layer.py:124:        y_norm(self, 1)
src/olmo/layer.py:125:        y_parts(self, 1)
src/olmo/layer.py:127:        gate_up_open(self, late)
src/olmo/layer.py:130:        load_next()
src/olmo/layer.py:135:    def down_product(self, load_more):
src/olmo/layer.py:145:        load_more(self.ex.arrived["part0"])
src/olmo/layer.py:158:    def final_rows(self, begin_next):
src/olmo/final.py:6:def gain_rows(s, bank):
src/olmo/final.py:7:    ps = s.bank(bank, [P, CW], F32, "gm")
src/olmo/final.py:8:    s.products(ps[:], [(s.rep8[:], s.gm8[:])])
src/olmo/final.py:28:    ps = s.own_ss[i] = s.bank(bank, [P, 1], F32, "oss")
src/olmo/final.py:39:    st, tot = s.fs[i], s.bank(bank, [P, 1], F32, "ft")
src/olmo/plan.py:77:def make_matrices(s):
src/olmo/plan.py:82:def make_late_matrices(s):
src/olmo/attention.py:8:def qk_scales(s, bank):
src/olmo/attention.py:9:    ps = s.bank(bank, [P, 4], F32, "tot")
src/olmo/attention.py:10:    sums_over_ranks(s, ps[:], s.ssq_all[:], s.sel4[:])
src/olmo/attention.py:20:    ps, blocks = s.bank(bank, [P, H, P], BF, "ht"), [src[:, h * E : (h + 1) * E] for h in range(H)]
src/olmo/attention.py:23:    s.sc[i] = [s.bank(b, [P, (i + 1) * P], F32, "sc") for b in banks]
src/olmo/attention.py:50:        ps, blocks = s.bank(banks[h], [P, nr, P], BF, "pt"), [s.pn[i][:, h, tokens(r)] for r in range(nr)]
src/olmo/attention.py:55:        ps = s.bank(banks[h], [P, P], F32, "mx")
src/olmo/ffn.py:5:def gate_up_open(s, ms):
src/olmo/ffn.py:7:        s.gu[m] = s.bank(m, [P, 2, T], F32, f"gu{m}")
src/olmo/ffn.py:41:        ps = s.bank(banks[c], [P, w], F32, "dn")
src/olmo/ffn.py:52:    ps = {n: s.bank(b, [P, 512], F32, "dn") for n, b in zip(ns, banks)}
src/olmo/qkv.py:5:def spread_angles(s, bank):
src/olmo/qkv.py:6:    ps = s.bank(bank, [P, NT, 2, 64], F32, "ang")
src/olmo/qkv.py:10:            pair = [(s.comb[:, off : off + P], s.ang4[:, :, b, :])]
src/olmo/qkv.py:16:def spread_gains(s, bank):
src/olmo/qkv.py:19:        ps = s.bank(bank + n, [P, 2 - n, CW], F32, "gb")
src/olmo/qkv.py:20:        s.products(ps[:], [(s.consts.ones[0:1, :], s.grow[:, js, :])])
(48 lines in all)
~~~

The last grep shows gm8 and rep8 read in gain_rows, ang4, comb and grow in qkv.py, and sel4 in qk_scales, while load_next stands at olmo/layer.py line 130; those tiles are thus used before g_a_row takes their bytes. The printed lines do not show where xy5 is awaited relative to hid3. The question left is whether the changed kernel passes.

## Verdict

1. The change moves t5enc rows 4 and 5 into the olmo block and repacks zone, late_zone and olmo's weights.
2. Late tiles: late_zone is 140.03 to 163.03 KB, w_d 96 to 116 (40 x 512 bytes). Early gate_up tiles take 116 to 140, over zone; the tiles at 96, 104, 140, 148 and 156 are loaded after the last late row, and wo (86 to 94) misses outp3 (85.5 to 86).
3. Hid over hid: hid4 takes hid0's bytes and hid5 takes hid1's. W0 and W1 await out0 and out1 from all cores before G4 and G5, which proves D0 and D1 done.
4. Hid over mix: hid2 (0 to 10 KB) lies on mix2 to mix4. I0 needs arrived xy4 and precedes G2, but that holds the w_down load, not the hid2 send. Hid3 (10 to 20 KB) lies on mix4 and mix5; X5 precedes G3, but the place of the xy5 wait (layer.py line 142) was not read, so this weighs most and stays open; it is likely ordered.
5. Slots: HANDED is 2, so rows 2 and 3 keep the settle slot; 31 becomes 29, and olmo gains two rows and one settle slot, as close() requires.
6. Columns: onto_every picks hidden unit q*NF+j, and the w_down rearrangement (r p j) matches it.
7. g_a_row at 76 is loaded after the readers of olmo's small tiles. Banks 7, 6 and 5 are likely free at the fills; their evacuations were not all read.
8. Likely result: passes.

Forecast: passes.

## The check

~~~text
tile_stack_falcon_t5_olmo_t5dec_b.py: 49 modules, 3299 lines
Relative error of output 0 in the simulator: 4.741e-03
Relative error of output 1 in the simulator: 6.352e-03
Relative error of output 2 in the simulator: 7.200e-03
Relative error of output 3 in the simulator: 8.179e-03
1 passed
~~~

## What the pass rests on

The check passed, and the open point was where the xy5 arrival stands relative to the hid3 send, since new hid3 (10 to 20 KB of zone) covers part of mix4 and mix5. In src/t5enc/layer.py around line 142, which steps take the xy arrivals, and with which hold?

~~~text
$ cat -n src/t5enc/layer.py | sed -n '115,167p'
115	            softmax(self, u)
116	        return {
117	            "S": unit,
118	            "P": lambda u: transpose_p(self, u),
119	            "A": lambda u: attend(self, u),
120	            "N": lambda i: normalize(self, i),
121	            "M": lambda i: send_mix(self, i),
122	            "H": lambda i: self.arrive("mix", i, [mix_view(self, i)], hold=True),
123	            "Y": lambda i: residual_t(self, i),
124	            "V": lambda b: project_v(self, b)(),
125	            "Q": lambda i: project_qk(self, 0, i)(),
126	            "O": lambda i: project_o(self, i),
127	            "X": lambda i: send_xy(self, i),
128	        }
129	    def _feed_forward_steps(self):
130	        later = [lambda: None]
131	        def up(i, j):
132	            if j == 0:
133	                ffn_columns(self, 0)
134	                ffn_stats(self, 0)
135	            activate, gate = ffn_up(self, i, j)
136	            if j == 0:
137	                ffn_row(self, 0)
138	            later.pop()()
139	            activate()
140	            later.append(gate)
141	            if j == 2:
142	                ffn_columns(self, 1)
143	                ffn_stats(self, 1)
144	            if j == NF - 1:
145	                later.pop()()
146	                send_hid(self, i)
147	        def unit(i):
148	            if i == 1:
149	                ffn_row(self, i)
150	            ffn_unit(self, i)
151	            if i + 1 < NT:
152	                ffn_stats(self, i + 1)
153	            if i == 2:
154	                self.arrive("xy", NT - 1, [self.xy[NT - 1]], hold=True)
155	            send_hid(self, i)
156	            if i + 1 < NT:
157	                ffn_row_on_pool(self, i + 1)
158	            else:
159	                reload_arithmetic(self, self.colf[:, 0:1])
160	        def dn(i):
161	            down(self, i, 0, CW)
162	            send_out(self, i, 0, CW)
163	        def load_down(_):
164	            self.stream(down_loads(self), behind=self.ex.arrived["xy", NT - 2], name="t5enc_down")
165	        load = lambda n: self.load_next[n](self.ex.arrived["out", 0])
166	        return {"F": up, "G": unit, "D": dn, "W": lambda i: store_out(self, i), "L": load, "I": load_down}
~~~

The senders of xy and of the square sums live with send_xy, imported from src/t5enc/oproj.py. The question is which sends and arrivals they make, and whether those hold later collectives.

~~~text
$ cat -n src/t5enc/oproj.py | sed -n '1,75p'
1	from src.common.hw import ACTF, ALU, P, tokens
2	from src.common.products import evacuate, plus, transpose_blocks
3	from src.t5enc.config import NT
4	from src.t5enc.plan import N_XY, SSQ_GROUPS, mix_view, slots, ssq_group, ssq_view, xy_view
5	from src.t5enc.qkv import blocks_of, row_broadcast, rows_of, rstd_of, two_halves
6	def residual_t(e, i):
7	    view = blocks_of(e.next_bank(), 6)
8	    blocks = [e.xs[:, i + k, tokens(m)] for m in range(2) for k in range(3)]
9	    transpose_blocks(e, view, blocks)
10	    out = e.xres[:, :, i * P : (i + 3) * P].rearrange("p m (k t) -> p m k t", t=P)
11	    e.nc.vector.tensor_copy(out, view.rearrange("p (m k) t -> p m k t", m=2))
12	def project_o(e, i):
13	    nc, bank = e.nc, e.next_bank()
14	    e.project(two_halves(bank), e.w_o, slots(mix_view(e, i)))
15	    xy = e.xyraw[:, :, tokens(i)]
16	    plus(e, xy, two_halves(bank), e.xres[:, :, tokens(i)])
17	    for m in range(2):
18	        pay = e.xyp[i % N_XY][:, tokens(m)]
19	        evacuate(e, "dve", pay, xy[:, m, :], gain=e.g_m[:, m : m + 1])
20	    nc.scalar.activation(out=two_halves(e.sq[i % N_XY]), in_=xy, func=ACTF.Square)
21	def send_xy(e, i):
22	    nc = e.nc
23	    e.spread("xy", i, xy_view(e, i), e.xyp[i % N_XY][:])
24	    if i < NT - 1:
25	        e.arrive("xy", i, [e.xy[i]])
26	    sq, bank = e.sq[i % N_XY], e.next_bank()
27	    e.products(bank[:, 0:1], ((sq[:, tokens(m)], e.consts.ones[:, 0:1]) for m in range(2)))
28	    n = ssq_group(i)
29	    col, rows, k = e.ssqcol[i % 2], e.ssqrow[n], SSQ_GROUPS[n].index(i)
30	    nc.vector.tensor_copy(col[:, 0:1], bank[:, 0:1])
31	    nc.vector.transpose(rows[:, 32 * k : 32 * k + 32], col[:])
32	    if i == SSQ_GROUPS[n][-1]:
33	        landing = e.ssq[n][:].rearrange("p (r c) -> p r c", r=8)
34	        e.spread("ssq", n, landing[0:P:32], rows[0:P:32, :])
35	        e.arrive("ssq", n, [e.ssq[n]])
36	def ffn_columns(e, i):
37	    flat = e.sst[i % 2]
38	    e.nc.vector.transpose(flat[:].rearrange("p (r c) -> p r c", r=8), ssq_view(e, i))
39	def ffn_stats(e, i):
40	    part, n = e.sst[i % 2][:].rearrange("p (r c) -> p c r", r=8)[:, 0, :], 8
41	    while n > 1:
42	        n //= 2
43	        total = e.ssq2[:, 8 * i + n : 8 * i + 2 * n]
44	        e.nc.gpsimd.tensor_tensor(total, part[:, 0:n], part[:, n : 2 * n], ALU.add)
45	        part = total
46	    if i < 2:
47	        rstd_of(e, part, e.rstd2[:, i : i + 1], e.split2[:, 2 * i : 2 * i + 2])
48	    else:
49	        rstd_of(e, part, e.colf[:, 0:1])
50	def ffn_row(e, i):
51	    row_broadcast(e, e.split2[:, 2 * i : 2 * i + 2], e.rb2[i % 2][:])
52	def ffn_row_on_pool(e, i):
53	    rows_of(e, e.colf, e.rb2[i % 2])
~~~

The W0 and W1 arrivals of out0 and out1 in ffn.py line 72 use hold, which exchange.py line 95 passes on as block_collective. The question is what lib/concourse/tile.py says of block_collective.

~~~text
$ grep -rnE block_collective lib/concourse/tile.py
(library or docs, not printed)
~~~

src/t5enc/layer.py lines 153 to 155 hold for xy5 just before hid2 is sent, and oproj.py lines 24 and 25 leave xy0 to xy4 without hold. The grep pointed to lib/concourse/tile.py lines 734 to 806. Which later instructions does an arrival with block_collective order there?

~~~text
$ cat -n lib/concourse/tile.py | sed -n '734,808p'
(library or docs, not printed)
~~~

By the docstring of wait_inc there, a wait with block_collective=True executes on Pool, and the later sends of the same collective are not issued before the count is reached. New hid2 covers mix2, mix3 and the first 2 KB of mix4, which are bytes 8 to 10 KB of zone. The question for this run is whether the xy5 hold before hid2 guards those mix4 bytes.

The executed wait for xy5 at i == 2 in unit keeps the hid2 send on Pool behind the xy5 arrivals, and each core sends xy5 after its O4 and O5 have read mix4 and mix5. The new plan puts hid2 at 0 to 10 KB of zone and mix4 at 8 to 12 KB. With the wait one unit later, the sum chain before hid2 proves just the mix3 reads, through square-sum group 2, so a peer's hid2 write and O4's mix4 read should be unordered: a data race.

~~~diff
--- a/src/t5enc/layer.py
+++ b/src/t5enc/layer.py
@@ -150,7 +150,7 @@
             ffn_unit(self, i)
             if i + 1 < NT:
                 ffn_stats(self, i + 1)
-            if i == 2:
+            if i == 3:
                 self.arrive("xy", NT - 1, [self.xy[NT - 1]], hold=True)
             send_hid(self, i)
             if i + 1 < NT:
~~~

The kernel should build, and the race detector should stop the run with a RaceCondition on the zone tile, likely between a peer's hid2 broadcast write and the read of mix4 in the output projection.

~~~text
tile_stack_falcon_t5_olmo_t5dec_b.py: 49 modules, 3299 lines
E   concourse.bass_interp.WorkerRaceCondition: Worker process crashed during simulation: 1 (exit code 1), 2 (exit code 1), 3 (exit code 1), 4 (exit code 1), 6 (exit code 1), 7 (exit code 1)
E   Worker 1 raised bass_rust.RaceCondition: Multi-core race on zone_13123: prior op issued by core 0, current op issued by core 7 (detected on core 0)
E   WRITE(zone_13123) without proper synchronization with prior op READ(zone_13123) which is core 0 PE instruction #6980, but this WRITE is only synchronized with core 0 PE instructions through #6938.
E   Prior Instruction I-14757 :  PE Matmult out=[dt.float32@bank5_14380_set+128:[[512, 128], [1, 128]]] in=[dt.bfloat16@zone_13123_set+4608:[[12304, 128], [1, 128]], dt.bfloat16@w_o_13136_set+1152:[[4096, 128], [1, 128]]] start_tensor_calc=False stop_tensor_calc=False tile_size=(128, 128) tile_position=(0, 0) ldweights=False  layer=timed_kernel/t5enc.feed_forward
E   Current Instruction I-15288 :  PL RemoteDMABroadcastHostgenTriggerAnt wait:S[DMAHOSTGEN1_88]>=80 out=[dt.bfloat16@zone_13123_set:[[12304, 128], [1, 5120]]] in=[dt.bfloat16@hid2_13649_set:[[640, 128], [1, 640]]] contiguous_bytes=1280 remote_sem=139 remote_sem_name=collective_18_88 local_sem_update=SyncUpdate(sync_type='semaphore', id=170, ant_name='DMAHOSTGEN1_88', update_mode='sem-add-imm', update_value=16, update_reg=None) src_stride_d=0 src_stride_i=262144 src_stride_j=0 dst_stride_s=1280 dst_stride_i=262144 dst_stride_j=0 dim_i=128 dim_j=1 dst_shared=False cce=0 cce_dtype=0 replica_group_size=8 port_peer_only=False  layer=timed_kernel/t5enc.feed_forward
E   Prior READ AP: PhysicalAccessPattern(ap=[[12304, 128], [1, 128]], offset=4608, dtype=dt.bfloat16, dynamic_ap_info=None, memref='zone_13123', memsetref='zone_13123_set', shape_register=None, bass_ap=None)
E   Current WRITE AP: PhysicalAccessPattern(ap=[[12304, 128], [1, 640]], offset=4480, dtype=dt.bfloat16, dynamic_ap_info=None, memref='zone_13123', memsetref='zone_13123_set', shape_register=None, bass_ap=None)
E   Shadow view of prior READ:105
E   Shadow view of current WRITE:2617
E   Prior Instruction Traceback:
E     File "test_sim_stack_falcon_t5_olmo_t5dec_b.py", line 1161, in test_tile_stack_falcon_t5_olmo_t5dec_b
E       _rtest()
E     File "test_sim_stack_falcon_t5_olmo_t5dec_b.py", line 867, in test_tile_stack_falcon_t5_olmo_t5dec_b
E       _ret = tile_stack_falcon_t5_olmo_t5dec_b_kernel(tc, ins, outs)
E     File "src/main.py:7, in tile_stack_falcon_t5_olmo_t5dec_b_kernel
E       schedule__run(program, ins, outs)
E     File "src/schedule.py:35, in schedule__run
E       x = t5enc.feed_forward(load_next=olmo.load_first, load_more=olmo.load_more)
E     File "src/t5enc/layer.py:63, in feed_forward
E       common_order__run(t5enc_config__FEED_FORWARD, steps)
E     File "src/common/order.py:6, in common_order__run
E       steps[step[0]](*map(int, step[1:].split(".")))
E     File "src/t5enc/layer.py:126, in <lambda>
E       "O": lambda i: t5enc_oproj__project_o(self, i),
E     File "src/t5enc/oproj.py:14, in t5enc_oproj__project_o
E       e.project(t5enc_qkv__two_halves(bank), e.w_o, t5enc_plan__slots(t5enc_plan__mix_view(e, i)))
E     File "src/common/program.py:58, in project
E       last = self.products(out[:, n, :], common_products__onto_columns(w, x, m), **how)
E     File "src/common/program.py:55, in products
E       return common_products__accumulate(self, out, pairs, each=self.ex.covered if self.covers and self.ex else None, **how)
E     File "src/common/products.py:7, in common_products__accumulate
E       inst = layer.nc.tensor.matmul(out, lhsT=lhsT, rhs=rhs, start=start, stop=stop, **how)
E   Current Instruction Traceback:
E     File "test_sim_stack_falcon_t5_olmo_t5dec_b.py", line 1161, in test_tile_stack_falcon_t5_olmo_t5dec_b
E       _rtest()
E     File "test_sim_stack_falcon_t5_olmo_t5dec_b.py", line 867, in test_tile_stack_falcon_t5_olmo_t5dec_b
E       _ret = tile_stack_falcon_t5_olmo_t5dec_b_kernel(tc, ins, outs)
E     File "src/main.py:7, in tile_stack_falcon_t5_olmo_t5dec_b_kernel
E       schedule__run(program, ins, outs)
E     File "src/schedule.py:35, in schedule__run
...
E       trigger = self.tc.nc.gpsimd.remote_dma_broadcast_einops(
E     File "concourse/bass.py", line 830, in remote_dma_broadcast_einops
E   (The other workers' errors are in this exception's `raised`, and on stderr.)
1 failed
~~~

## Why

In the changed src/t5enc/plan.py, hid2 takes bytes 0 to 10 KB of zone, which cover mix2, mix3 and the first 2 KB of mix4. In src/t5enc/layer.py, unit takes the xy5 arrival with hold=True at i == 2, just before send_hid. With only that arrival moved to i == 3, core 7's hid2 broadcast was unordered with core 0's read of mix4 in project_o, and the detector reported a RaceCondition on zone. No run isolates the late rows, the weight places or the slot counts; the passing run covers them together.

In these runs, the changed kernel passed with the held xy5 arrival ahead of the hid2 send, while the changed kernel with that arrival after the send raced on mix4's bytes.

Read before the verdict: src/t5enc/plan.py:1-80, src/t5enc/ffn.py:1-80, src/t5enc/layer.py:20-98, src/olmo/plan.py:1-80, src/olmo/layer.py:24-103, src/common/exchange.py:1-80, src/common/exchange.py:81-160, src/t5dec/plan.py:1-70.
